# Will this change to a Trainium2 kernel pass its check?

The kernel runs 3 model parts in a row (tinyllama, hgrn, minicpm2) on the 8 cores of one Trainium2 chip. It is written with Tile and Bass and kept as a source tree under src/, which a build step joins into one file. The check builds it, runs it in the instruction-level simulator with the race detector on, and compares the outputs with a reference. The source before the change passes.

## The change

~~~diff
--- a/src/minicpm2/weights.py
+++ b/src/minicpm2/weights.py
@@ -15,8 +15,8 @@
         calm("wqkv3", [128, 12, QKV], qkv, 8),
         calm("v3", [128, N, BLOCKS * E], cache("v_past"), 3),
         calm("wo3", [64, 8 * GROUPS, OWN], plain(ins["w_o"], p=64), 12),
-        Load("wgu3", [128, 12, 2 * FF], paired(ins["w_gate"], 0, FF, OWN) + paired(ins["w_up"], FF, FF, OWN)),
-        Load("wd3", [FF_ROWS, 32, OWN], down),
+        calm("wgu3", [128, 12, 2 * FF], paired(ins["w_gate"], 0, FF, OWN) + paired(ins["w_up"], FF, FF, OWN), 2),
+        calm("wd3", [FF_ROWS, 32, OWN], down, 2),
     ]
 def vectors(ins):
     return [("m_" + n, ins[n]) for n in ("g_a", "g_m")]
--- a/src/schedule.py
+++ b/src/schedule.py
@@ -42,10 +42,10 @@
     t.gains = Vectors(cx, "gains", range(16), t_weights.gain_pieces(ti), cx.nc.scalar, step=4)
     gate = lambda d, i: Gate(lambda: d.get(i))
     tl, hl, ml = t_weights.loads(cx, ti), h_weights.loads(hi), m_weights.loads(mi)
-    t.x1all, t.y0T, h.mixed, h.x1all, h.parts, m.seen = {}, {}, {}, {}, {}, {}
+    t.x1all, t.y0T, h.mixed, h.x1all, h.parts = {}, {}, {}, {}, {}
     rotary = lambda: t_weights.rotary(cx, t.p)
     t.mixed = {}
-    order = [*tl[:6], rotary, *tl[6:-3], gate(t.x1all, 0), *tl[-3:], *hl[:-1], gate(h.mixed, 1), hl[-1], *ml[:4], gate(m.seen, "x"), *ml[4:]]
+    order = [*tl[:6], rotary, *tl[6:-3], gate(t.x1all, 1), *tl[-3:], *hl[:-1], gate(h.mixed, 1), hl[-1], *ml]
     cx.stream = Stream(cx, order)
     t.p = t_plan.plan(cx)
     h.p = h_plan.plan(cx, t.p)
@@ -130,8 +130,6 @@
     h_out.finish(cx, h, 2)
     m.y1, m.early_free, m.hidden_free = h.y1[2], [h.x1[2]], cx.pe.now()
     m_entry.entry(cx, m)
-    m.seen["x"] = m.xall
-    cx.stream.advance()
     m_project.clear_queries(cx, m)
     run(keys)
     m_warm.warm_up(cx, m, 6)
~~~

## Review

The diff turns wgu3 and wd3 from Load into calm, moves gate x1all from key 0 to key 1, and drops the seen gate. Starting from those names in the diff: where are calm, Load, Gate, Stream, x1all, seen and the two weights defined and used?

~~~text
$ grep -rnE 'calm\b|Load\(|Gate\b|class Stream|x1all|\.seen|wgu3|wd3|stream\.' src
src/minicpm2/warm.py:4:    w, here = cx.stream.get("wqkv3")
src/minicpm2/output.py:7:    w, here = cx.stream.get("wo3")
src/minicpm2/output.py:11:    cx.stream.free("wo3", m)
src/minicpm2/output.py:18:    s.x1all = cx.exchange.gather("x13", p.xall[1][:], p.xm[1][:], end, stat)
src/minicpm2/values.py:6:    v, here = cx.stream.get("v3")
src/minicpm2/values.py:28:    cx.stream.free("v3", m)
src/minicpm2/project.py:11:    w, here = cx.stream.get("wqkv3")
src/minicpm2/weights.py:11:    calm = lambda name, shape, pieces, step: Load(name, shape, cut(pieces, step), calm=True)
src/minicpm2/weights.py:14:        calm("k3", [128, N, BLOCKS * E], cache("k_past"), 3),
src/minicpm2/weights.py:15:        calm("wqkv3", [128, 12, QKV], qkv, 8),
src/minicpm2/weights.py:16:        calm("v3", [128, N, BLOCKS * E], cache("v_past"), 3),
src/minicpm2/weights.py:17:        calm("wo3", [64, 8 * GROUPS, OWN], plain(ins["w_o"], p=64), 12),
src/minicpm2/weights.py:18:        Load("wgu3", [128, 12, 2 * FF], paired(ins["w_gate"], 0, FF, OWN) + paired(ins["w_up"], FF, FF, OWN)),
src/minicpm2/weights.py:19:        Load("wd3", [FF_ROWS, 32, OWN], down),
src/minicpm2/ffn.py:10:    w, here = cx.stream.get("wgu3")
src/minicpm2/ffn.py:12:    joined = join_halves(cx, x[:], N, N, s.x1all)
src/minicpm2/ffn.py:13:    r = gathered_root(cx, p.cols[0:N, 0:3], x[:], 8, D, N, s.x1all)
src/minicpm2/ffn.py:17:        m = cx.pe.tick(chain(cx, bank.f[0:N, 0:FF], [(t, w[:, k, FF * h : FF * h + FF]) for k, t in enumerate(operand(x))], {0: [*free, here, s.x1all], 8: [joined]}))
src/minicpm2/ffn.py:19:    cx.stream.free("wgu3", m)
src/minicpm2/ffn.py:31:    w, here = cx.stream.get("wd3")
src/minicpm2/ffn.py:34:    cx.stream.free("wd3", m)
src/minicpm2/ffn.py:35:    cx.stream.free("wqkv3", m)
src/minicpm2/cache.py:8:    k, here = cx.stream.get("k3")
src/minicpm2/scores.py:8:    k, _ = cx.stream.get("k3")
src/minicpm2/scores.py:25:    cx.stream.free("k3", m)
src/schedule.py:6:from src.common.stream import Gate, Stream
src/schedule.py:43:    gate = lambda d, i: Gate(lambda: d.get(i))
src/schedule.py:45:    t.x1all, t.y0T, h.mixed, h.x1all, h.parts, m.seen = {}, {}, {}, {}, {}, {}
src/schedule.py:48:    order = [*tl[:6], rotary, *tl[6:-3], gate(t.x1all, 0), *tl[-3:], *hl[:-1], gate(h.mixed, 1), hl[-1], *ml[:4], gate(m.seen, "x"), *ml[4:]]
src/schedule.py:63:    cx.stream.advance()
src/schedule.py:124:    cx.stream.free("h_wd", cx.pe.now())
src/schedule.py:133:    m.seen["x"] = m.xall
src/schedule.py:134:    cx.stream.advance()
src/schedule.py:148:    y1_here = h_out.send_rows(cx, "y1r", list(zip(map(flat, h.p.y1all), (x[:] for x in h.p.y1))), h.y1, m.mixall, m.x1all)
src/common/stream.py:3:    def __init__(self, name, shape, pieces, calm=False):
src/common/stream.py:4:        self.name, self.shape, self.pieces, self.calm = name, shape, pieces, calm
src/common/stream.py:14:class Gate:
src/common/stream.py:17:class Stream:
src/common/stream.py:23:        self.calm_sems = [cx.tc.alloc_semaphore(f"calm{k}") for k in range(2)]
src/common/stream.py:44:            if isinstance(x, Gate):
(84 lines in all)
~~~

The grep showed calm is a Load with calm=True over cut pieces in weights.py line 11, and that stream.py holds Gate, Stream and two calm semaphores at line 23. Following Load, Gate and calm from the diff: how does the stream pick a semaphore, slot and wait for a calm load and for a plain one?

~~~text
$ cat -n src/common/stream.py | sed -n '1,80p'
1	from src.common.order import Mark
2	class Load:
3	    def __init__(self, name, shape, pieces, calm=False):
4	        self.name, self.shape, self.pieces, self.calm = name, shape, pieces, calm
5	        self.after, self.freed, self.mark, self.tile = [], None, None, None
6	    def bytes(self):
7	        n = 2
8	        for x in self.shape[1:]:
9	            n *= x
10	        return -(-n // 32) * 32
11	class Pad:
12	    def __init__(self, size):
13	        self.size = size
14	class Gate:
15	    def __init__(self, mark):
16	        self.mark = mark
17	class Stream:
18	    SEMS = 14
19	    def __init__(self, cx, loads):
20	        self.cx, self.queue = cx, [x for x in loads if not isinstance(x, Pad)]
21	        self.loads = {x.name: x for x in loads if isinstance(x, Load)}
22	        self.sems = [cx.tc.alloc_semaphore(f"stream{k}") for k in range(self.SEMS)]
23	        self.calm_sems = [cx.tc.alloc_semaphore(f"calm{k}") for k in range(2)]
24	        self.counts, self.sent = {}, 0
25	        size = cx.arena.end["ring"] - cx.arena.start["ring"]
26	        head, live = 0, []
27	        for x in loads:
28	            if isinstance(x, Pad):
29	                head += x.size
30	            if not isinstance(x, Load):
31	                continue
32	            if head + x.bytes() > size:
33	                head = 0
34	            lo, hi = head, head + x.bytes()
35	            x.after = [y for a, b, y in live if a < hi and lo < b]
36	            left = [(a, min(b, lo), y) for a, b, y in live if a < lo] + [(max(a, hi), b, y) for a, b, y in live if b > hi]
37	            live = left + [(lo, hi, x)]
38	            x.tile = cx.arena.tile("ring", x.name, x.shape, at=lo)
39	            head = hi
40	    def advance(self):
41	        cx, nc = self.cx, self.cx.nc
42	        while self.queue and self._may_go(self.queue[0]):
43	            x = self.queue.pop(0)
44	            if isinstance(x, Gate):
45	                cx.hold(nc.sync, x.mark())
46	                continue
47	            if callable(x):
48	                x()
49	                continue
50	            if not x.pieces:
51	                x.mark = [m for y in x.after for m in y.freed]
52	                continue
53	            for y in x.after:
54	                cx.hold(nc.sync, *y.freed)
55	            if x.calm:
56	                for n, piece in enumerate(x.pieces):
57	                    x.mark = [x.mark[-1] if n else None, self._send(x, [piece], self.calm_sems[n % 2])]
58	            else:
59	                self.sent += 1
60	                x.mark = self._send(x, x.pieces, self.sems[self.sent % self.SEMS])
61	    def _send(self, x, pieces, sem):
62	        sp, count = self.cx.nc.sync, self.counts.get(sem.name, 0)
63	        if count:
64	            self.cx.hold(sp, Mark(sem, count))
65	        for part, source in pieces:
66	            source = source(sp) if callable(source) else source
67	            sp.dma_start(out=part(x.tile), in_=source).then_inc(sem, 16)
68	            count += 16
69	        self.counts[sem.name] = count
70	        return Mark(sem, count)
71	    def _may_go(self, x):
72	        return x.mark() is not None if isinstance(x, Gate) else callable(x) or all(y.freed is not None for y in x.after)
73	    def get(self, name):
74	        self.advance()
75	        x = self.loads[name]
76	        assert x.mark is not None, f"{name} has not been sent for"
77	        return x.tile, x.mark
78	    def free(self, name, *marks):
79	        self.loads[name].freed = marks
80	        self.advance()
~~~

The grep placed the order list at schedule.py line 48 and stream.advance at lines 63 and 134, the latter removed by the diff. Reading around the first hunk of schedule.py: what fills t.x1all, and what runs around it?

~~~text
$ cat -n src/schedule.py | sed -n '28,107p'
28	        store(cx, outs[1], h.p.y1all)
29	        tc.no_sync_barrier()
30	        with cx.critical("decode_last"):
31	            m_ffn.ffn_out(cx, m)
32	            cx.exchange.finish()
33	            arrived(cx, [m.p.y2all], [m.y2all])
34	        cx.nc.sync.dma_start(out=outs[2][:, :], in_=flat(m.p.y2all))
35	def states(cx):
36	    t, h, m = SimpleNamespace(), SimpleNamespace(), SimpleNamespace()
37	    ti, hi, mi = cx.inputs("tinyllama"), cx.inputs("hgrn"), cx.inputs("minicpm2")
38	    cx.consts = Consts(cx)
39	    names, pieces = own_rows(h_weights.vectors(hi) + m_weights.vectors(mi))
40	    t.vectors = h.vectors = m.vectors = Vectors(cx, "late", names, pieces, cx.nc.gpsimd)
41	    t.own = Vectors(cx, "own_g", ["g", "g+"], t_weights.own_pieces(cx, ti), cx.nc.gpsimd)
42	    t.gains = Vectors(cx, "gains", range(16), t_weights.gain_pieces(ti), cx.nc.scalar, step=4)
43	    gate = lambda d, i: Gate(lambda: d.get(i))
44	    tl, hl, ml = t_weights.loads(cx, ti), h_weights.loads(hi), m_weights.loads(mi)
45	    t.x1all, t.y0T, h.mixed, h.x1all, h.parts, m.seen = {}, {}, {}, {}, {}, {}
46	    rotary = lambda: t_weights.rotary(cx, t.p)
47	    t.mixed = {}
48	    order = [*tl[:6], rotary, *tl[6:-3], gate(t.x1all, 0), *tl[-3:], *hl[:-1], gate(h.mixed, 1), hl[-1], *ml[:4], gate(m.seen, "x"), *ml[4:]]
49	    cx.stream = Stream(cx, order)
50	    t.p = t_plan.plan(cx)
51	    h.p = h_plan.plan(cx, t.p)
52	    m.p = m_plan.plan(cx, h.p)
53	    for s, names in ((t, "r hT projected turned v qkT p_read pT_read attended mixT x1 x1_turned hid parts down y0"), (h, "prepared s x1 x1_turned hid y1")):
54	        for n in names.split():
55	            setattr(s, n, {})
56	    t.glu_done, t.next = None, h.p
57	    h.y0T, h.y0, h.trailed, h.done, h.gate_free = t.y0T, t.y0, [None, None], [None, None], [None, None]
58	    m.keys = {}
59	    return t, h, m
60	def prompt(cx, t, h, m):
61	    three = range(3)
62	    t.vectors.clear()
63	    cx.stream.advance()
64	    cx.consts.identity(t.gains.load)
65	    cx.consts.masks()
66	    cx.exchange.open()
67	    t.gains.turn()
68	    for i in three:
69	        t_entry.entry(cx, t, i)
70	    t_weights.shape_rotary(cx, t.p)
71	    t.own.load()
72	    t_weights.own_columns(cx, t.p)
73	    t.vectors.load(t.vectors.cleared)
74	    h_weights.bias(cx, h.p)
75	    m_weights.rotary(cx, m.p)
76	    projects, attends, outputs, x1s, ins, outs, t.ends = ([f(cx, t, i) for i in three] for f in (t_project.project, t_attend.attend, t_output.output, t_output.finish, t_in.ffn_in, t_out.ffn_out, t_out.finish))
77	    warm(cx, 8, t.p.hT[0][:, 0:4, :].rearrange("p k t -> p (k t)"), *t.hT[0])
78	    step(*projects[:2])
79	    run(projects[0])
80	    step(projects[2])
81	    run(projects[1])
82	    weave(attends[0], projects[2])
83	    step(attends[1], attends[1])
84	    run(outputs[0], attends[1])
85	    t.vectors.turn()
86	    t.own.turn()
87	    step(attends[2], attends[2])
88	    run(outputs[1])
89	    step(x1s[0])
90	    weave(attends[2], x1s[0])
91	    run(outputs[2])
92	    step(x1s[1])
93	    t_in.join_columns(cx, t)
94	    weave(ins[0], x1s[1], pause(5), x1s[2])
95	    run(ins[1])
96	    h_weights.forget_bias(cx, h)
97	    m_weights.shape_rotary(cx, m.p)
98	    run(ins[2])
99	    run(outs[0])
100	    weave(outs[1], pause(4), t.ends[0])
101	    weave(outs[2], pause(4), t.ends[1])
102	def recurrence(cx, t, h):
103	    three = range(3)
104	    h.glu_done, h.trail_free = t.glu_done, [t.down[2]]
105	    h_gates.join_columns(cx, h)
106	    gates, h.x1s = ([f(cx, h, i) for i in three] for f in (h_gates.gates, h_output.finish))
107	    part = cx.exchange.ends("part")
~~~

stream.py lines 55 to 60 show a calm load alternating two semaphores and keeping a two-element list as mark; schedule.py lines 28 to 107 did not show what fills t.x1all. Still open are list marks in readers, calm counts, cut shapes, sync blocking and ring overlap. Following hold and Mark from stream.py lines 1 and 45: are list marks flattened and None skipped?

~~~text
$ cat -n src/common/order.py | sed -n '1,70p'
1	from collections import namedtuple
2	Mark = namedtuple("Mark", "sem value section", defaults=(None,))
3	class Progress:
4	    def __init__(self, cx, name):
5	        self.cx, self.sem, self.count = cx, cx.tc.alloc_semaphore(name), 0
6	    def tick(self, inst):
7	        inst.then_inc(self.sem, 1)
8	        self.count += 1
9	        return self.now()
10	    def now(self):
11	        return Mark(self.sem, self.count, self.cx.section) if self.count else None
12	class Holds:
13	    def __init__(self, cx):
14	        self.cx, self.passed = cx, {}
15	    def __call__(self, engine, *marks):
16	        for m in marks:
17	            if isinstance(m, list):
18	                self(engine, *m)
19	                continue
20	            if m is None or m.section not in (None, self.cx.section):
21	                continue
22	            key = engine.engine, m.sem.name, m.section
23	            if self.passed.get(key, 0) < m.value:
24	                engine.wait_ge(m.sem, m.value)
25	                self.passed[key] = m.value
26	def run(*stages):
27	    for s in stages:
28	        for _ in s:
29	            pass
30	def step(*stages):
31	    for s in stages:
32	        next(s, None)
33	def pause(gaps):
34	    for _ in range(gaps):
35	        yield
36	def weave(main, *others):
37	    left = list(others)
38	    for _ in main:
39	        while left:
40	            if next(left[0], left) is left:
41	                left.pop(0)
42	                continue
43	            break
44	    run(*left)
~~~

Nothing read so far shows what cut, paired and down produce. From weights.py lines 11 to 19: into how many pieces does step 2 cut wgu3 and wd3, and do those pieces cover the whole tile with matching destination and source?

~~~text
$ cat -n src/minicpm2/weights.py | sed -n '1,50p'
1	from src.common.order import Mark
2	from src.common.rows import cut, paired, plain
3	from src.common.stream import Load
4	from src.common.types import ALU
5	from src.minicpm2.config import BLOCKS, E, FF, FF_BLOCKS, FF_ROWS, GROUPS, N, OWN, QKV
6	def loads(ins):
7	    cache = lambda n: [(lambda t: t[:], ins[n].rearrange("b o (p j) e -> p (b o) (j e)", j=BLOCKS))]
8	    qkv = []
9	    for n, lo, w in (("w_q", 0, OWN), ("w_k", OWN, E), ("w_v", OWN + E, E)):
10	        qkv += paired(ins[n], lo, w, OWN)
11	    calm = lambda name, shape, pieces, step: Load(name, shape, cut(pieces, step), calm=True)
12	    down = [(lambda t: t[:].rearrange("p (c j) n -> p c (j n)", j=FF_BLOCKS), ins["w_down"].rearrange("(c p j) n -> p c (j n)", p=FF_ROWS, j=FF_BLOCKS))]
13	    return [
14	        calm("k3", [128, N, BLOCKS * E], cache("k_past"), 3),
15	        calm("wqkv3", [128, 12, QKV], qkv, 8),
16	        calm("v3", [128, N, BLOCKS * E], cache("v_past"), 3),
17	        calm("wo3", [64, 8 * GROUPS, OWN], plain(ins["w_o"], p=64), 12),
18	        Load("wgu3", [128, 12, 2 * FF], paired(ins["w_gate"], 0, FF, OWN) + paired(ins["w_up"], FF, FF, OWN)),
19	        Load("wd3", [FF_ROWS, 32, OWN], down),
20	    ]
21	def vectors(ins):
22	    return [("m_" + n, ins[n]) for n in ("g_a", "g_m")]
23	def rotary(cx, p):
24	    nc, ins = cx.nc, cx.inputs("minicpm2")
25	    sem = cx.tc.alloc_semaphore("minicpm2_rotary")
26	    for j, n in enumerate(("cos", "sin")):
27	        nc.gpsimd.dma_start(out=p.cs[:, j, :], in_=ins[n].rearrange("o e -> (o e)").partition_broadcast(N)).then_inc(sem, 16)
28	    p.cs_in = Mark(sem, 32)
29	def shape_rotary(cx, p):
30	    dve = cx.nc.vector
31	    cx.hold(dve, p.cs_in)
32	    for h in range(2):
33	        cx.dve.tick(dve.tensor_copy(p.cos[:, 32 * h : 32 * h + 32], p.cs[:, 0, :]))
34	        p.ready = cx.dve.tick(dve.tensor_scalar(p.sin[:, 32 * h : 32 * h + 32], p.cs[:, 1, :], (-1.0, 1.0)[h], None, ALU.mult))
~~~

The first grep showed ffn.py lines 10, 17 and 31 taking the marks of wgu3 and wd3. From those names: which instructions read the two tiles, do their waits take a list mark, and do lines 19, 34 and 35 free the loads?

~~~text
$ cat -n src/minicpm2/ffn.py | sed -n '1,50p'
1	from src.common.glu import glu_rows
2	from src.common.norm import gathered_root
3	from src.common.pipes import chain, turn
4	from src.common.rows import join_halves
5	from src.common.types import ACT, ALU
6	from src.minicpm2.config import D, FF, FF_BLOCKS, FF_ROWS, N, OWN, RESIDUAL_SCALE
7	from src.minicpm2.project import operand
8	def ffn_in(cx, s):
9	    nc, p = cx.nc, s.p
10	    w, here = cx.stream.get("wgu3")
11	    x = p.xall[1]
12	    joined = join_halves(cx, x[:], N, N, s.x1all)
13	    r = gathered_root(cx, p.cols[0:N, 0:3], x[:], 8, D, N, s.x1all)
14	    banks = []
15	    for h in range(2):
16	        bank, free = cx.arena.wide.take()
17	        m = cx.pe.tick(chain(cx, bank.f[0:N, 0:FF], [(t, w[:, k, FF * h : FF * h + FF]) for k, t in enumerate(operand(x))], {0: [*free, here, s.x1all], 8: [joined]}))
18	        banks.append(bank)
19	    cx.stream.free("wgu3", m)
20	    g, u = (b.f[0:N, 0:FF] for b in banks)
21	    read, end = glu_rows(cx, p.hid[:], g, u, p.cols[0:N, 2:3], p.silu[:], m, r)
22	    for b in banks:
23	        cx.arena.wide.give(b, read, end)
24	    bank, m = turn(cx, [(lambda h, j=j: h[0:FF_ROWS, N * j : N * j + N], p.hid[:, j:FF:FF_BLOCKS]) for j in range(FF_BLOCKS)], end)
25	    cx.hold(nc.scalar, m)
26	    end = cx.act.tick(nc.scalar.activation(p.hT[:], bank.h[0:FF_ROWS, 0 : FF_BLOCKS * N], ACT.Copy))
27	    cx.arena.small.give(bank, end)
28	    s.hall = cx.exchange.gather("hid3", p.hall[:], p.hT[:], end)
29	def ffn_out(cx, s):
30	    nc, p = cx.nc, s.p
31	    w, here = cx.stream.get("wd3")
32	    bank, free = cx.arena.wide.take()
33	    m = cx.pe.tick(chain(cx, bank.f[0:N, 0:OWN], [(p.hall[:, k // FF_BLOCKS, N * (k % FF_BLOCKS) : N * (k % FF_BLOCKS) + N], w[:, k, :]) for k in range(8 * FF_BLOCKS)], {0: [*free, here, s.hall]}))
34	    cx.stream.free("wd3", m)
35	    cx.stream.free("wqkv3", m)
36	    cx.hold(nc.vector, m, s.x1)
37	    end = cx.dve.tick(nc.vector.scalar_tensor_tensor(p.y2[:], bank.f[0:N, 0:OWN], RESIDUAL_SCALE, p.x1[:], ALU.mult, ALU.add))
38	    cx.arena.wide.give(bank, end)
39	    s.y2all = cx.exchange.gather("y2", p.y2all[:], p.y2[:], end)
~~~

order.py lines 16 to 21 flatten list marks and skip None; ffn.py lines 17 and 33 pass here through chain. cut is still unread, so cut(pieces, 2) stays open. Following the import at weights.py line 2: how does cut divide pieces, and what do paired and plain slice?

~~~text
$ cat -n src/common/rows.py | sed -n '1,60p'
1	from src.common.types import ACT
2	def plain(w, cols=None, p=128):
3	    src = w.rearrange("(k p) n -> p k n", p=p)
4	    return [(lambda t: t[:], src if cols is None else src[:, :, cols])]
5	def paired(w, at, width, slab):
6	    v = w.rearrange("(c r) n -> r c n", r=slab)
7	    whole = slab // 128
8	    out = [(lambda t, b=b: t[:, 8 * b : 8 * b + 8, at : at + width], v[128 * b : 128 * b + 128]) for b in range(whole)]
9	    rest = v[128 * whole : slab].rearrange("r (c h) n -> r h c n", h=2)
10	    for h in range(2):
11	        out.append((lambda t, h=h: t[64 * h : 64 * h + 64, 8 * whole : 8 * whole + 4, at : at + width], rest[:, h]))
12	    return out
13	def cut(pieces, step):
14	    out = []
15	    for part, src in pieces:
16	        for lo in range(0, src.shape[1], step):
17	            mid = slice(lo, min(lo + step, src.shape[1]))
18	            out.append((lambda t, part=part, mid=mid: part(t)[:, mid], src[:, mid]))
19	    return out
20	def join_halves(cx, every, col, n, *after):
21	    v = every.rearrange("p (c h) f -> p c h f", h=2)
22	    cx.hold(cx.nc.scalar, *after)
23	    return cx.act.tick(cx.nc.scalar.activation(v[64:128, :, 0, col : col + n], v[0:64, :, 1, col : col + n], ACT.Copy))
~~~

Sections decide which freed marks sync waits for, by order.py line 20, and schedule.py lines 28 to 107 did not show the removed advance. Reading around the third hunk: which stages run before and after line 134, what frees loads there, and which sync transfers follow?

~~~text
$ cat -n src/schedule.py | sed -n '102,165p'
102	def recurrence(cx, t, h):
103	    three = range(3)
104	    h.glu_done, h.trail_free = t.glu_done, [t.down[2]]
105	    h_gates.join_columns(cx, h)
106	    gates, h.x1s = ([f(cx, h, i) for i in three] for f in (h_gates.gates, h_output.finish))
107	    part = cx.exchange.ends("part")
108	    weave(gates[0], pause(5), t.ends[2])
109	    run(gates[1])
110	    run(h_output.output(cx, h, 0, 0, *part))
111	    h.msg_free, h.flow_free = cx.exchange.ends("y0"), [t.y0[2]]
112	    weave(gates[2], pause(6), h.x1s[0])
113	    run(h_output.output(cx, h, 1, 1, *part))
114	def recurrence_feed_forward(cx, h):
115	    ins = [h_in.ffn_in(cx, h, i) for i in range(3)]
116	    out = lambda i, slot, *before: h_out.ffn_out(cx, h, i, slot, *cx.exchange.ends(*before))
117	    weave(ins[0], h_output.output(cx, h, 2, 0, *cx.exchange.ends("s0")), pause(4), h.x1s[1])
118	    run(out(0, 1, "s1"))
119	    weave(ins[1], pause(5), h.x1s[2])
120	    run(out(1, 0, "s2"))
121	    h_out.finish(cx, h, 0)
122	    run(ins[2])
123	    run(out(2, 1, "half0"))
124	    cx.stream.free("h_wd", cx.pe.now())
125	def decode_entry(cx, h, m):
126	    keys = m_cache.turn_keys(cx, m)
127	    for _ in range(5):
128	        step(keys)
129	    h_out.finish(cx, h, 1)
130	    h_out.finish(cx, h, 2)
131	    m.y1, m.early_free, m.hidden_free = h.y1[2], [h.x1[2]], cx.pe.now()
132	    m_entry.entry(cx, m)
133	    m.seen["x"] = m.xall
134	    cx.stream.advance()
135	    m_project.clear_queries(cx, m)
136	    run(keys)
137	    m_warm.warm_up(cx, m, 6)
138	    y0_here = h_out.send_rows(cx, "y0r", y0_pairs(h.p), h.y0, m.xall)
139	    arrived(cx, h.p.y0all, [y0_here])
140	def decode_tokens(cx, h, m):
141	    m_project.project(cx, m)
142	    m_warm.warm_up(cx, m, 4)
143	    m_scores.scores(cx, m)
144	    m_warm.warm_up(cx, m, 10)
145	    m_values.values(cx, m)
146	    m_warm.warm_up(cx, m, 16)
147	    m_output.output(cx, m)
148	    y1_here = h_out.send_rows(cx, "y1r", list(zip(map(flat, h.p.y1all), (x[:] for x in h.p.y1))), h.y1, m.mixall, m.x1all)
149	    m_warm.warm_up(cx, m, 14)
150	    m_ffn.ffn_in(cx, m)
151	    m_warm.warm_up(cx, m, 12)
152	    arrived(cx, h.p.y1all, [y1_here, m.hall])
153	def arrived(cx, tiles, marks):
154	    sp = cx.nc.sync
155	    cx.hold(sp, *marks)
156	    sp.clobber_nop([sp.lower_ap(t[:]) for t in tiles])
157	def flat(tile):
158	    return tile[:].rearrange("p c n -> p (c n)")
159	def y0_pairs(p):
160	    whole = [flat(t) for t in p.y0all]
161	    near = [(w[:, 0:NEXT_D], y[:, 0:NEXT]) for w, y in zip(whole, p.y0)]
162	    return near + [(w[:, NEXT_D:], y[:, NEXT:]) for w, y in zip(whole, p.y0)]
163	def store(cx, out, tiles):
164	    for i, t in enumerate(tiles):
165	        cx.nc.sync.dma_start(out=out[128 * i : 128 * i + 128, :], in_=flat(t))
~~~

schedule.py line 48 keeps the order tl, hl, ml, but ring sizes and the loads around the x1all gate were not shown. Following ring from stream.py lines 25 and 38 and loads from schedule.py line 44: what are the ring bounds, loads, frees and other sync transfers?

~~~text
$ grep -rnE 'ring"|nc\.sync|[^_]Load\(|Pad\(|calm\(|stream\.free|stream\.get|def critical|section =|s\.x1all\[|t\.x1all' src
src/minicpm2/warm.py:4:    w, here = cx.stream.get("wqkv3")
src/minicpm2/output.py:7:    w, here = cx.stream.get("wo3")
src/minicpm2/output.py:11:    cx.stream.free("wo3", m)
src/minicpm2/values.py:6:    v, here = cx.stream.get("v3")
src/minicpm2/values.py:28:    cx.stream.free("v3", m)
src/minicpm2/project.py:11:    w, here = cx.stream.get("wqkv3")
src/minicpm2/weights.py:11:    calm = lambda name, shape, pieces, step: Load(name, shape, cut(pieces, step), calm=True)
src/minicpm2/weights.py:14:        calm("k3", [128, N, BLOCKS * E], cache("k_past"), 3),
src/minicpm2/weights.py:15:        calm("wqkv3", [128, 12, QKV], qkv, 8),
src/minicpm2/weights.py:16:        calm("v3", [128, N, BLOCKS * E], cache("v_past"), 3),
src/minicpm2/weights.py:17:        calm("wo3", [64, 8 * GROUPS, OWN], plain(ins["w_o"], p=64), 12),
src/minicpm2/weights.py:18:        Load("wgu3", [128, 12, 2 * FF], paired(ins["w_gate"], 0, FF, OWN) + paired(ins["w_up"], FF, FF, OWN)),
src/minicpm2/weights.py:19:        Load("wd3", [FF_ROWS, 32, OWN], down),
src/minicpm2/ffn.py:10:    w, here = cx.stream.get("wgu3")
src/minicpm2/ffn.py:19:    cx.stream.free("wgu3", m)
src/minicpm2/ffn.py:31:    w, here = cx.stream.get("wd3")
src/minicpm2/ffn.py:34:    cx.stream.free("wd3", m)
src/minicpm2/ffn.py:35:    cx.stream.free("wqkv3", m)
src/minicpm2/cache.py:8:    k, here = cx.stream.get("k3")
src/minicpm2/scores.py:8:    k, _ = cx.stream.get("k3")
src/minicpm2/scores.py:25:    cx.stream.free("k3", m)
src/schedule.py:34:        cx.nc.sync.dma_start(out=outs[2][:, :], in_=flat(m.p.y2all))
src/schedule.py:45:    t.x1all, t.y0T, h.mixed, h.x1all, h.parts, m.seen = {}, {}, {}, {}, {}, {}
src/schedule.py:48:    order = [*tl[:6], rotary, *tl[6:-3], gate(t.x1all, 0), *tl[-3:], *hl[:-1], gate(h.mixed, 1), hl[-1], *ml[:4], gate(m.seen, "x"), *ml[4:]]
src/schedule.py:124:    cx.stream.free("h_wd", cx.pe.now())
src/schedule.py:154:    sp = cx.nc.sync
src/schedule.py:165:        cx.nc.sync.dma_start(out=out[128 * i : 128 * i + 128, :], in_=flat(t))
src/common/arena.py:4:    "ring": 121600,
src/common/stream.py:25:        size = cx.arena.end["ring"] - cx.arena.start["ring"]
src/common/stream.py:38:            x.tile = cx.arena.tile("ring", x.name, x.shape, at=lo)
src/common/stream.py:45:                cx.hold(nc.sync, x.mark())
src/common/stream.py:54:                cx.hold(nc.sync, *y.freed)
src/common/stream.py:62:        sp, count = self.cx.nc.sync, self.counts.get(sem.name, 0)
src/common/context.py:22:    def critical(self, name):
src/tinyllama/ffn_out.py:8:    w = [cx.stream.get(f"wd{j}") for j in range(3)]
src/tinyllama/ffn_out.py:17:            cx.stream.free(f"wd{j}", s.down[i])
src/tinyllama/output.py:8:    w, here = cx.stream.get("wo")
src/tinyllama/output.py:12:        cx.stream.free("wo", cx.pe.now())
src/tinyllama/output.py:25:    s.x1all[i] = cx.exchange.gather(f"x1{i}", p.x1all[i][:], p.x1m[i][:], end, stat)
src/tinyllama/project.py:11:        w, here = cx.stream.get(n)
(76 lines in all)
~~~

rows.py lines 13 to 19 show cut slices both sides of axis 1 alike; the last grep stopped at 40 of 76 lines, so the other models' loads, the rest of their frees, and any Pad, are not shown. From the diff's order of tl, hl, ml: which loads, pads, sizes and frees precede wgu3 in the ring, and where is gather defined?

~~~text
$ grep -rnE '[^s] Pad\(|\bPad\([^s]|^ +\*?\[?(Load|calm)\(|Load\(f?"|def (gather|ends|finish|open)\(|stream\.free\("(h_|w)|stream\.free\(f|^[A-Z_, 0-9]+ = [^A-Zm]*[0-9]|^(OWN|FF|QKV|BLOCKS)\b.* = |"ring"|at="ring' src
src/minicpm2/config.py:1:N, FIRST = 24, 104
src/minicpm2/config.py:2:D, OWN, HALF = 1536, 192, 64
src/minicpm2/config.py:3:K_TILES = 12
src/minicpm2/config.py:4:E, GROUPS, PAIRS, BLOCKS, PAST = 64, 3, 12, 5, 640
src/minicpm2/config.py:6:QKV = (GROUPS + 2) * E
src/minicpm2/config.py:7:FF, FF_BLOCKS, FF_ROWS = 480, 4, 120
src/minicpm2/config.py:8:SCORE_SCALE, RESIDUAL_SCALE = 0.125, 0.194
src/minicpm2/output.py:11:    cx.stream.free("wo3", m)
src/minicpm2/weights.py:14:        calm("k3", [128, N, BLOCKS * E], cache("k_past"), 3),
src/minicpm2/weights.py:15:        calm("wqkv3", [128, 12, QKV], qkv, 8),
src/minicpm2/weights.py:16:        calm("v3", [128, N, BLOCKS * E], cache("v_past"), 3),
src/minicpm2/weights.py:17:        calm("wo3", [64, 8 * GROUPS, OWN], plain(ins["w_o"], p=64), 12),
src/minicpm2/weights.py:18:        Load("wgu3", [128, 12, 2 * FF], paired(ins["w_gate"], 0, FF, OWN) + paired(ins["w_up"], FF, FF, OWN)),
src/minicpm2/weights.py:19:        Load("wd3", [FF_ROWS, 32, OWN], down),
src/minicpm2/ffn.py:19:    cx.stream.free("wgu3", m)
src/minicpm2/ffn.py:34:    cx.stream.free("wd3", m)
src/minicpm2/ffn.py:35:    cx.stream.free("wqkv3", m)
src/minicpm2/scores.py:5:PARTS = ((0, 512), (512, PAST + 1 - 512))
src/schedule.py:124:    cx.stream.free("h_wd", cx.pe.now())
src/common/arena.py:4:    "ring": 121600,
src/common/stream.py:18:    SEMS = 14
src/common/stream.py:25:        size = cx.arena.end["ring"] - cx.arena.start["ring"]
src/common/stream.py:38:            x.tile = cx.arena.tile("ring", x.name, x.shape, at=lo)
src/common/consts.py:4:MASKED = -(2.0**100)
src/common/exchange.py:6:NODE = 128
src/common/exchange.py:8:    ARRIVALS = 16
src/common/exchange.py:11:    def gather(self, name, every, mine, *after):
src/common/exchange.py:38:    def open(self):
src/common/exchange.py:42:    def ends(self, *kinds):
src/common/exchange.py:44:    def finish(self):
src/common/types.py:4:EPS = 1e-6
src/common/types.py:5:CORES = 8
src/tinyllama/ffn_out.py:17:            cx.stream.free(f"wd{j}", s.down[i])
src/tinyllama/ffn_out.py:18:def finish(cx, s, i):
src/tinyllama/config.py:1:TOKENS, TILES, T = 384, 3, 128
src/tinyllama/config.py:2:D, OWN, NEXT, REST = 2048, 256, 192, 64
src/tinyllama/config.py:3:NEXT_D = 8 * NEXT
src/tinyllama/config.py:4:HEADS, E = 4, 64
src/tinyllama/config.py:6:QKV = QUERY + 2 * KEYS
src/tinyllama/config.py:7:FF, WHOLE, HALF = 704, 5, 64
(64 lines in all)
~~~

The grep placed gather, open, ends and finish at exchange.py lines 11 to 44 and gave FF 480, OWN 192, FF_BLOCKS 4; it stopped before the other weights. tinyllama output.py line 25 sets t.x1all from gather, which the moved gate waits on. How does gather signal its mark, from which engine, and is that count exclusive to it?

~~~text
$ cat -n src/common/exchange.py | sed -n '1,60p'
1	from functools import reduce
2	from operator import and_
3	from concourse.replica_groups import get_cc_xor_peer_info
4	from src.common.order import Mark
5	from src.common.types import F32, I32
6	NODE = 128
7	class Exchange:
8	    ARRIVALS = 16
9	    def __init__(self, cx):
10	        self.cx, self.sent = cx, []
11	    def gather(self, name, every, mine, *after):
12	        return self._send(name, every, mine, after, repeat="R p f -> S p R f")
13	    def scatter(self, name, every, mine, *after):
14	        return self._send(name, every, mine, after, rearrange="R p (S f) -> S p R f")
15	    def _send(self, name, every, mine, after, **pattern):
16	        cx, pool = self.cx, self.cx.nc.gpsimd
17	        arrived, done = (cx.tc.alloc_semaphore(f"{name}_{end}") for end in ("in", "out"))
18	        cx.hold(pool, *after)
19	        pool.remote_dma_broadcast_einops(every.bitcast(I32), mine.bitcast(I32), remote_sem=arrived, local_sem=done, **pattern)
20	        end = Mark(done, pool.remote_dma_broadcast_local_sem_inc)
21	        self.sent.append((name, end))
22	        return Mark(arrived, self.ARRIVALS)
23	    def to_first(self, name, tiles, *after):
24	        cx, pool = self.cx, self.cx.nc.gpsimd
25	        arrived, done = (cx.tc.alloc_semaphore(f"{name}_{end}") for end in ("in", "out"))
26	        cx.hold(pool, *after)
27	        for arm in pool.switch_core_id(n=NODE):
28	            routes = [get_cc_xor_peer_info(arm.logical - arm.logical % 8 + r, r) for r in range(8)]
29	            mask = reduce(and_, (x.peer_dma_mask for x in routes))
30	            each, mine = len(tiles) * mask.bit_count(), routes[arm.logical % 8]
31	            for every, own in tiles:
32	                lo, n = arm.logical % 8 * own.shape[1], own.shape[1]
33	                pool.remote_dma(every[:, lo : lo + n], own, remote_sem=arrived, local_sem=done, pid=mine.peer_pid, routing_id=mine.peer_routing_id, dma_engine_mask=mask)
34	            if arm.logical % 8:
35	                pool.sem_inc(arrived, 8 * each)
36	        self.sent.append((name, Mark(done, each)))
37	        return Mark(arrived, 8 * each)
38	    def open(self):
39	        cx, t = self.cx, self.cx.consts.minus_half
40	        every = cx.arena.tile("const", "hello", [128, 8, 1], F32)
41	        self.opened = self.gather("hello", every[:], t[:], cx.consts.half_ready)
42	    def ends(self, *kinds):
43	        return [end for name, end in self.sent if name.startswith(kinds)]
44	    def finish(self):
45	        self.cx.hold(self.cx.nc.gpsimd, self.opened, *self.ends(""))
~~~

The earlier grep stopped at 40 of 64 lines and did not show the loads named h_, of which schedule.py line 124 frees h_wd. Following that name and Pad from stream.py line 11: which h_ loads exist, with what sizes, and which lines read and free them?

~~~text
$ grep -rnE '"h_|f"h_|\bPad\([^s]|stream\.(get|free)\((f"|n|name)|Load\((f|n|")' src
src/minicpm2/weights.py:11:    calm = lambda name, shape, pieces, step: Load(name, shape, cut(pieces, step), calm=True)
src/minicpm2/weights.py:18:        Load("wgu3", [128, 12, 2 * FF], paired(ins["w_gate"], 0, FF, OWN) + paired(ins["w_up"], FF, FF, OWN)),
src/minicpm2/weights.py:19:        Load("wd3", [FF_ROWS, 32, OWN], down),
src/schedule.py:124:    cx.stream.free("h_wd", cx.pe.now())
src/tinyllama/ffn_out.py:8:    w = [cx.stream.get(f"wd{j}") for j in range(3)]
src/tinyllama/ffn_out.py:17:            cx.stream.free(f"wd{j}", s.down[i])
src/tinyllama/ffn_out.py:26:    out = turn_out(cx, y, 256, p.y0m[i], s.vectors.col("h_g_a", 2), end, s.vectors.ready)
src/tinyllama/project.py:11:        w, here = cx.stream.get(n)
src/tinyllama/project.py:16:            cx.stream.free(n, m)
src/tinyllama/weights.py:8:    x = [Load(f"x{i}", [128, D], [(lambda t: t[:], ins["x"][T * i : T * i + T, :])]) for i in range(TILES)]
src/tinyllama/weights.py:10:    qkv = [Load(n, [128, 16, w], [(lambda t: t[:].rearrange("p (g j) n -> p g (j n)", j=STEP), view(n))]) for n, w in (("w_q", QUERY), ("w_k", KEYS), ("w_v", KEYS))]
src/tinyllama/weights.py:11:    gu = [Load(n, [128, 16, FF], _rows_of_x1(ins[n])) for n in ("w_gate", "w_up")]
src/tinyllama/weights.py:13:    wd = [Load(f"wd{j}", [128, 2, D], cut([(lambda t: t[:], down[:, 2 * j : 2 * j + 2, :])], 1), calm=True) for j in range(2)]
src/tinyllama/weights.py:14:    wd.append(Load("wd2", [128, 2, D], [(lambda t: t[:, 0, :], down[:, 4, :]), (lambda t: t[0:HALF, 1, :], ins["w_down"][128 * WHOLE : FF, :])], calm=True))
src/tinyllama/weights.py:18:        Load("wo", [128, 2, D], plain(ins["w_o"])),
src/tinyllama/weights.py:19:        Pad(5632),
src/tinyllama/weights.py:21:        Load("gu_half", [128, 16, 2 * HALF], []),
src/tinyllama/ffn_in.py:8:        w, here = cx.stream.get(n)
src/tinyllama/entry.py:7:    x, here = cx.stream.get(f"x{i}")
src/tinyllama/entry.py:21:    cx.stream.free(f"x{i}", m, squared)
src/hgrn/ffn_out.py:6:    w, here = cx.stream.get("h_wd")
src/hgrn/gates.py:68:    feed = tick(nc.vector.scalar_tensor_tensor(gate[:, 1, :], gate[:, 1, :], s.vectors.col("h_b_u", 2)[0:rows, h : h + 1], soft[:, 2, :], ALU.add, ALU.mult))
src/hgrn/output.py:29:    end = turn_out(cx, xb, OWN, p.x1m[i], s.vectors.col("h_g_m", 2), b)
src/hgrn/weights.py:10:        Load("wo2", [128, 2, D], out),
src/hgrn/weights.py:11:        Load("yu_half", [128, 12, 2 * HALF], []),
src/hgrn/weights.py:12:        Load("yuf", [128, 12, 3 * OWN], yuf),
src/hgrn/weights.py:13:        Load("h_wgu", [128, 12, 2 * FF], paired(ins["w_mgate"], 0, FF, OWN) + paired(ins["w_mup"], FF, FF, OWN)),
src/hgrn/weights.py:14:        Load("h_wd", [128, 4, D], cut(plain(ins["w_mdown"]), 1), calm=True),
src/hgrn/weights.py:17:    return [("h_" + n, ins[n]) for n in ("g_a", "b_u", "b_f", "g_m")]
src/hgrn/weights.py:24:    s.b_f = cx.dve.tick(cx.nc.vector.tensor_scalar(s.p.b_f[:], s.vectors.col("h_b_f", 2), 1.5, 0.5, ALU.add, ALU.mult))
src/hgrn/ffn_in.py:8:    w, here = cx.stream.get("h_wgu")
src/hgrn/ffn_in.py:23:        cx.stream.free("h_wgu", m)
~~~

The last grep showed the h_ loads in hgrn/weights.py lines 13 and 14 and one Pad at tinyllama/weights.py line 19; the frees of wo2, yu_half and yuf were not shown, so ring reuse by wgu3 and wd3 without the m.seen gate stays open in part. exchange.py lines 17 to 22 give each gather its own semaphore and one fixed count. Does the changed kernel pass the check?

## Verdict

1. The change cuts wgu3 and wd3 into calm pieces, moves one gate to x1all[1], and drops the m.seen gate.
2. Coverage: with FF 480 and OWN 192, paired gives axis-1 lengths 8, 4 and 4 for gate and again for up. rows.py 16-18 cuts source and destination alike; down has 32 / 4 = 8 groups. Nothing is left unwritten.
3. Counts: the mark holds the last two pieces (stream.py 57). Before each piece sync waits for the former count of that semaphore (62-64), so the two marks cover all earlier pieces. order.py 17-20 flattens the list and skips None; ffn.py 17 and 33 hand it to chain, whose body was not read.
4. Gate: exchange.py 17-22 gives every gather its own semaphore, sent from gpsimd, so the semaphore of x1all[1] is named by one gather call alone. Sync waits on a mark already issued, which closes no cycle on these lines.
5. Ring: addresses do not change, since Stream places loads in the same order. Without the m.seen gate wgu3 and wd3 may be sent earlier, but stream.py 72 requires every overlapped load to be freed and line 54 holds sync on those marks, of which order.py 20 skips any of another section. This risk weighs most: the frees of wo2, yu_half and yuf were not read, so whether their marks cover all readers is open. Likely they do.
6. The result is likely a pass.

Forecast: passes.

## The check

~~~text
tile_stack_tinyllama_hgrn_minicpm2.py: 45 modules, 1529 lines
Relative error of output 0 in the simulator: 4.346e-03
Relative error of output 1 in the simulator: 6.054e-03
Relative error of output 2 in the simulator: 5.971e-03
1 passed
~~~

## What the pass rests on

The kernel passed, so the open point of wo2, yu_half and yuf frees did not fire; the frees themselves are still unread. With the m.seen gate gone, stream.py line 54 is the candidate guard of wgu3's bytes. From the load names in hgrn/weights.py lines 10 to 12: which lines in hgrn read and free these loads, and with which marks?

~~~text
$ grep -rnE 'stream\.|wo2|yu_half|yuf' src/hgrn
src/hgrn/ffn_out.py:6:    w, here = cx.stream.get("h_wd")
src/hgrn/gates.py:7:    w, here = cx.stream.get("yuf")
src/hgrn/gates.py:8:    half, room = cx.stream.get("yu_half")
src/hgrn/gates.py:19:    w, here = cx.stream.get("yuf")
src/hgrn/gates.py:20:    half, _ = cx.stream.get("yu_half")
src/hgrn/gates.py:42:        cx.stream.free("yuf", m)
src/hgrn/gates.py:43:        cx.stream.free("yu_half", m)
src/hgrn/output.py:8:    w, here = cx.stream.get("wo2")
src/hgrn/output.py:12:        cx.stream.free("wo2", cx.pe.now())
src/hgrn/weights.py:7:    yuf = [x for j, n in enumerate(("w_y", "w_u", "w_f")) for x in paired(ins[n], OWN * j, OWN, OWN)]
src/hgrn/weights.py:10:        Load("wo2", [128, 2, D], out),
src/hgrn/weights.py:11:        Load("yu_half", [128, 12, 2 * HALF], []),
src/hgrn/weights.py:12:        Load("yuf", [128, 12, 3 * OWN], yuf),
src/hgrn/ffn_in.py:8:    w, here = cx.stream.get("h_wgu")
src/hgrn/ffn_in.py:23:        cx.stream.free("h_wgu", m)
~~~

The ring addresses of the tinyllama loads were not shown beyond single lines; Pad stands at tinyllama/weights.py line 19 and gu_half at line 21. From those lines: what is the exact order of the loads, so that wgu3's offset and the loads under it can be worked out?

~~~text
$ cat -n src/tinyllama/weights.py | sed -n '1,30p'
1	from concourse import bass
2	from src.common.order import Mark
3	from src.common.rows import cut, plain
4	from src.common.stream import Load, Pad
5	from src.common.types import ALU
6	from src.tinyllama.config import D, FF, HALF, KEYS, NEXT, NEXT_D, OWN, QUERY, REST, STEP, T, TILES, WHOLE
7	def loads(cx, ins):
8	    x = [Load(f"x{i}", [128, D], [(lambda t: t[:], ins["x"][T * i : T * i + T, :])]) for i in range(TILES)]
9	    view = lambda n: ins[n].rearrange("(g p j) n -> p g (j n)", p=128, j=STEP)
10	    qkv = [Load(n, [128, 16, w], [(lambda t: t[:].rearrange("p (g j) n -> p g (j n)", j=STEP), view(n))]) for n, w in (("w_q", QUERY), ("w_k", KEYS), ("w_v", KEYS))]
11	    gu = [Load(n, [128, 16, FF], _rows_of_x1(ins[n])) for n in ("w_gate", "w_up")]
12	    down = ins["w_down"][0 : 128 * WHOLE, :].rearrange("(k p) n -> p k n", p=128)
13	    wd = [Load(f"wd{j}", [128, 2, D], cut([(lambda t: t[:], down[:, 2 * j : 2 * j + 2, :])], 1), calm=True) for j in range(2)]
14	    wd.append(Load("wd2", [128, 2, D], [(lambda t: t[:, 0, :], down[:, 4, :]), (lambda t: t[0:HALF, 1, :], ins["w_down"][128 * WHOLE : FF, :])], calm=True))
15	    return [
16	        *x,
17	        *qkv,
18	        Load("wo", [128, 2, D], plain(ins["w_o"])),
19	        Pad(5632),
20	        *gu,
21	        Load("gu_half", [128, 16, 2 * HALF], []),
22	        *wd,
23	    ]
24	def _rows_of_x1(w):
25	    out = [(lambda t: t[:].rearrange("p (c h) n -> p c h n", h=2)[:, :, 0], w[0:NEXT_D, :].rearrange("(c r) n -> r c n", r=NEXT)[0:128])]
26	    for c in range(8):
27	        for h, row in enumerate((NEXT * c + 128, NEXT_D + REST * c)):
28	            out.append((lambda t, c=c, h=h: t[64 * h : 64 * h + 64, 2 * c + 1], w[row : row + REST, :]))
29	    return out
30	def gain_pieces(ins):
~~~

Sizes in the ring need the widths in the configurations; tinyllama/config.py lines 1 to 7 printed in part and the widths of hgrn not at all. From the names D, FF, OWN, HALF, QUERY and KEYS in the weights files: what are their values for tinyllama and hgrn?

~~~text
$ grep -rnE '^[A-Z0-9_, ]*\b(D|FF|OWN|HALF|QUERY|KEYS|STEP|E)\b[A-Z0-9_, ]* = ' src
src/minicpm2/config.py:2:D, OWN, HALF = 1536, 192, 64
src/minicpm2/config.py:4:E, GROUPS, PAIRS, BLOCKS, PAST = 64, 3, 12, 5, 640
src/minicpm2/config.py:7:FF, FF_BLOCKS, FF_ROWS = 480, 4, 120
src/tinyllama/config.py:2:D, OWN, NEXT, REST = 2048, 256, 192, 64
src/tinyllama/config.py:4:HEADS, E = 4, 64
src/tinyllama/config.py:5:QUERY, KEYS = HEADS * E, E
src/tinyllama/config.py:7:FF, WHOLE, HALF = 704, 5, 64
src/tinyllama/config.py:8:STEP = 4
src/hgrn/config.py:2:D, OWN, HALF = 1536, 192, 64
src/hgrn/config.py:4:FF, BLOCKS = 512, 4
~~~

The sizes read give wo2 at 112128 to 118272 and yu_half up to 121344, while wgu3 lies at 98304 to 121344, over both. hgrn/output.py lines 8 to 12 read and free wo2 with cx.pe.now(). Following that: for which tile is wo2 freed, and which PE instructions read it just before?

~~~text
$ cat -n src/hgrn/output.py | sed -n '1,32p'
1	from src.common.norm import squares
2	from src.common.pipes import turn_out
3	from src.common.reduce import add_parts, groups_of, send_partial
4	from src.common.types import ALU, F32
5	from src.hgrn.config import HALF, OWN, T
6	def output(cx, s, i, slot, *free):
7	    p = s.p
8	    w, here = cx.stream.get("wo2")
9	    lhs = [p.sm[i][:, 0:T], p.sm[i][0:HALF, T : 2 * T]]
10	    s.mixed[i] = yield from send_partial(cx, f"s{i}", p.stage[slot], p.mixed[i], groups_of(OWN), lhs, [w[:, 0, :], w[0:HALF, 1, :]], here, *s.s[i], *free)
11	    if i == 2:
12	        cx.stream.free("wo2", cx.pe.now())
13	def finish(cx, s, i):
14	    nc, p = cx.nc, s.p
15	    cx.hold_pool(s.y0[i], p.b_o_in, *s.flow_free)
16	    res = cx.pool.tick(nc.gpsimd.tensor_tensor(p.res[:, i, :], p.y0[i][:, 0:OWN], p.b_o[:], ALU.add))
17	    if i == 0:
18	        for t in range(3):
19	            cx.hold_pool(*s.msg_free)
20	            s.x1m_clear = cx.pool.tick(nc.gpsimd.memset(p.x1m[t][64:128, T : 2 * T], 0.0))
21	    bank, m = add_parts(cx, p.mixed[i], slice(0, T), s.mixed[i])
22	    xb = p.xb[i % 2]
23	    cx.hold(nc.vector, m, res, s.x1_turned.get(i - 2))
24	    b = cx.dve.tick(nc.vector.tensor_tensor(xb[:], bank.f[:, 0:OWN], p.res[:, i, :], ALU.add))
25	    s.x1[i] = cx.dve.tick(nc.vector.tensor_tensor(p.x1[:, i, :], bank.f[:, 0:OWN], p.res[:, i, :], ALU.add))
26	    cx.arena.wide.give(bank, s.x1[i])
27	    yield
28	    cx.hold(nc.scalar, *s.msg_free)
29	    end = turn_out(cx, xb, OWN, p.x1m[i], s.vectors.col("h_g_m", 2), b)
30	    s.x1_turned[i] = cx.pe.now()
31	    stat = squares(cx, p.junk[:, 0:OWN], p.x1[:, i, :], p.x1m[i][:].bitcast(F32)[:, 128:129], s.x1[i])
32	    s.x1all[i] = cx.exchange.gather(f"x1_2{i}", p.x1all[i][:], p.x1m[i][:], end, stat, s.x1m_clear)
~~~

hgrn/output.py lines 10 to 12 show wo2 read through send_partial for every tile and freed when i is 2, with the PE count of that moment; wgu3 overlaps wo2's bytes at 112128 to 118272. Before it sends a load with pieces, Stream.advance holds sync on the freed marks of the loads it overlaps, save marks of another section (order.py line 20). Does the kernel still pass when this wait is taken from wgu3 alone?

With the m.seen gate gone, the wait at stream.py lines 53 and 54 orders wgu3's transfers behind the freed marks of the loads they overlap, save marks of another section (order.py line 20). By the sizes read, wgu3 lies at 98304 to 121344, over the tail of wd1 and over all of wd2, wo2 and yu_half. wo2 is freed with a PE mark when i is 2. Without the wait for wgu3, sync keeps its place in the program, but nothing likely orders its writes behind the PE reads of wo2, so the race detector should report a data race there.

~~~diff
--- a/src/common/stream.py
+++ b/src/common/stream.py
@@ -50,7 +50,7 @@
             if not x.pieces:
                 x.mark = [m for y in x.after for m in y.freed]
                 continue
-            for y in x.after:
+            for y in (x.after if x.name != "wgu3" else ()):
                 cx.hold(nc.sync, *y.freed)
             if x.calm:
                 for n, piece in enumerate(x.pieces):
~~~

The build should succeed, and the run should fail with RaceCondition between a wgu3 transfer issued by sync and a PE read of wo2, or of yu_half, on the same ring bytes.

~~~text
tile_stack_tinyllama_hgrn_minicpm2.py: 45 modules, 1529 lines
E   concourse.bass_interp.WorkerRaceCondition: Worker process crashed during simulation: 1 (exit code 1), 2 (exit code 1), 3 (exit code 1), 4 (exit code 1), 5 (exit code 1), 6 (exit code 1), 7 (exit code 1), 8 (exit code 1)
E   Worker 1 raised bass_rust.RaceCondition: Single-core race (core 0)
E   WRITE(timed_kernel/wgu3_130) without proper synchronization with prior op READ(timed_kernel/wo2_121) which is PE instruction #1224, but this WRITE is only synchronized with PE instructions through #1215. The current op is SDMA packets on HWDGE queue of SP (qSPDynamicHW) engines 0,1,2,3,4,5,6,7,8,9,10,11,12,13,14,15 (#100 on engine 0).
E   Prior Instruction I-2579 :  PE Matmult wait:S[s0_out]>=16 out=[dt.float32@bank6_set:[[512, 128], [1, 384]]] in=[dt.bfloat16@timed_kernel/wo2_121_set:[[3072, 128], [1, 384]], dt.bfloat16@timed_kernel/sm2_220_set:[[256, 128], [1, 128]]] start_tensor_calc=True stop_tensor_calc=False tile_size=(128, 128) tile_position=(0, 0)  layer=timed_kernel
E   Current Instruction I-2641 :  SP DMACopy wait:S[calm1]>=304 out=[dt.bfloat16@timed_kernel/wgu3_130_set+5760:[[11520, 128], [960, 2], [1, 480]]] in=[dt.bfloat16@minicpm2_w_gate_set+552960:[[480, 128], [92160, 2], [1, 480]]] queue=qSPDynamicHW mode=Copy oob_is_err=True cce_op=AluOpType.bypass single_packet=False ant_dge_precooked=True  update:S[calm1]+=16 layer=timed_kernel
E   Prior READ AP: PhysicalAccessPattern(ap=[[3072, 128], [1, 384]], offset=0, dtype=dt.bfloat16, dynamic_ap_info=None, memref='timed_kernel/wo2_121', memsetref='timed_kernel/wo2_121_set', shape_register=None, bass_ap=None)
E   Current WRITE AP: PhysicalAccessPattern(ap=[[11520, 128], [960, 2], [1, 480]], offset=5760, dtype=dt.bfloat16, dynamic_ap_info=None, memref='timed_kernel/wgu3_130', memsetref='timed_kernel/wgu3_130_set', shape_register=None, bass_ap=None)
E   Shadow view of prior READ:1129
E   Shadow view of current WRITE:1382
E   Prior Instruction Traceback:
E     File "test_sim_stack_tinyllama_hgrn_minicpm2.py", line 1161, in test_tile_stack_tinyllama_hgrn_minicpm2
E       _rtest()
E     File "test_sim_stack_tinyllama_hgrn_minicpm2.py", line 867, in test_tile_stack_tinyllama_hgrn_minicpm2
E       _ret = tile_stack_tinyllama_hgrn_minicpm2_kernel(tc, ins, outs)
E     File "src/main.py:6, in tile_stack_tinyllama_hgrn_minicpm2_kernel
E       schedule__build(tc, ins, outs)
E     File "src/schedule.py:21, in schedule__build
E       schedule__recurrence_feed_forward(cx, h)
E     File "src/schedule.py:117, in schedule__recurrence_feed_forward
E       common_order__weave(ins[0], hgrn_output__output(cx, h, 2, 0, *cx.exchange.ends("s0")), common_order__pause(4), h.x1s[1])
E     File "src/common/order.py:40, in common_order__weave
E       if next(left[0], left) is left:
E     File "src/hgrn/output.py:10, in hgrn_output__output
E       s.mixed[i] = yield from common_reduce__send_partial(cx, f"s{i}", p.stage[slot], p.mixed[i], common_reduce__groups_of(hgrn_config__OWN), lhs, [w[:, 0, :], w[0:hgrn_config__HALF, 1, :]], here, *s.s[i], *free)
E     File "src/common/reduce.py:14, in common_reduce__send_partial
E       inst = pe.matmul(bank.f[:, 0:width], lhsT, w[:, cols], start=k == 0, stop=k == len(lhs) - 1)
E   Current Instruction Traceback:
E     File "test_sim_stack_tinyllama_hgrn_minicpm2.py", line 1161, in test_tile_stack_tinyllama_hgrn_minicpm2
E       _rtest()
E     File "test_sim_stack_tinyllama_hgrn_minicpm2.py", line 867, in test_tile_stack_tinyllama_hgrn_minicpm2
E       _ret = tile_stack_tinyllama_hgrn_minicpm2_kernel(tc, ins, outs)
E     File "src/main.py:6, in tile_stack_tinyllama_hgrn_minicpm2_kernel
E       schedule__build(tc, ins, outs)
E     File "src/schedule.py:21, in schedule__build
E       schedule__recurrence_feed_forward(cx, h)
E     File "src/schedule.py:117, in schedule__recurrence_feed_forward
E       common_order__weave(ins[0], hgrn_output__output(cx, h, 2, 0, *cx.exchange.ends("s0")), common_order__pause(4), h.x1s[1])
E     File "src/common/order.py:40, in common_order__weave
E       if next(left[0], left) is left:
E     File "src/hgrn/output.py:12, in hgrn_output__output
...
E     File "src/common/stream.py:67, in _send
E       sp.dma_start(out=part(x.tile), in_=source).then_inc(sem, 16)
E   caused by RuntimeError: in instruction I-2641: OpDebugInfo(OpDebugInfoData { op_name: None, tensorizer_id: None, filename: Some("tile_stack_tinyllama_hgrn_minicpm2.py"), lineno: Some(332), bass_funcname: Some("common_stream__Stream._send"), kernel_name: Some("test_tile_stack_tinyllama_hgrn_minicpm2:timed_kernel"), 
E   (The other workers' errors are in this exception's `raised`, and on stderr.)
1 failed
~~~

## Why

In the changed kernel wgu3 lies over bytes of wo2, and without the m.seen gate src/common/stream.py may send it, in its turn, once the loads under it are freed. src/hgrn/output.py line 12 frees wo2 with a PE mark when i is 2; in the failing run's traceback that call leads to wgu3's send. With lines 53 and 54 of stream.py holding sync on that mark, the kernel passed. With these waits skipped for wgu3 alone, RaceCondition was raised: the write was synchronized with PE only through #1215, while #1224 read wo2. The runs do not isolate the calm pieces, the wait on x1all[1] or wd3's order.

Sent from the freeing of wo2, wgu3's transfers held with sync waiting for wo2's PE mark and raced without the waits for the loads under them.

Read before the verdict: src/common/stream.py:1-80, src/schedule.py:28-107, src/common/order.py:1-70, src/minicpm2/weights.py:1-50, src/minicpm2/ffn.py:1-50, src/common/rows.py:1-60, src/schedule.py:102-165, src/common/exchange.py:1-60.
